# Will this change to a Trainium2 kernel pass its check?

The kernel runs 3 model parts in a row (gptneo, difft, gpt2xl) on the 8 cores of one Trainium2 chip. It is written with Tile and Bass and kept as a source tree under src/, which a build step joins into one file. The check builds it, runs it in the instruction-level simulator with the race detector on, and compares the outputs with a reference. The source before the change passes.

## The change

~~~diff
--- a/src/common/own.py
+++ b/src/common/own.py
@@ -63,27 +63,31 @@
     act.activation(out=m.ex_ln[:p, :n], in_=k.bank[7][:p, :n], func=ACT.Ln, scale=1.0 / width, bias=m.eps[:p, 0:1]).then_inc(s.ex_a, 1)
     act.wait_ge(s.ex_a, NORM * q + 2)
     act.activation(out=m.ex_rs[:p, :n], in_=m.ex_ln[:p, :n], func=ACT.Exp, scale=-0.5).then_inc(s.ex_a, 1)
-def gained(k, e, x, p, chunks, gain):
+def gained(k, e, q, x, p, chunks, gain, centred_=False):
     n = x.shape[2]
     ta = shaped(k.m.ex_ta, p, chunks, n)
-    k.pool.wait_ge(k.s.ex_v, DVE * e + 1)
-    k.pool.tensor_tensor(out=ta, in0=x, in1=gain.unsqueeze(2).to_broadcast([p, chunks, n]), op=ALU.mult).then_inc(k.s.ex_g, 1)
-def apply(k, e, q, h, p, chunks, gain, bias):
+    if centred_:
+        k.pool.wait_ge(k.s.ex_a, NORM * q + 1)
+    else:
+        k.pool.wait_ge(k.s.ex_v, DVE * e + 1)
+    src = ta if centred_ else x
+    k.pool.tensor_tensor(out=ta, in0=src, in1=gain.unsqueeze(2).to_broadcast([p, chunks, n]), op=ALU.mult).then_inc(k.s.ex_g, 1)
+def apply(k, e, q, h, p, chunks, bias):
     s, dve, m = k.s, k.dve, k.m
     n = h.shape[2]
-    over_t = lambda ap: ap.unsqueeze(2).to_broadcast([p, chunks, n])
-    ta, tb = shaped(m.ex_ta, p, chunks, n), shaped(m.ex_sq, p, chunks, n)
+    tb = shaped(m.ex_sq, p, chunks, n)
+    dve.wait_ge(s.ex_g, q + 1)
     dve.wait_ge(s.ex_a, NORM * q + 3)
-    dve.tensor_tensor(out=tb, in0=ta, in1=m.ex_rs[:p, :n].unsqueeze(1).to_broadcast([p, chunks, n]), op=ALU.mult).then_inc(s.ex_v, 2)
+    dve.tensor_tensor(
+        out=tb, in0=shaped(m.ex_ta, p, chunks, n), in1=m.ex_rs[:p, :n].unsqueeze(1).to_broadcast([p, chunks, n]), op=ALU.mult
+    ).then_inc(s.ex_v, 2)
     dve.wait_ge(s.ex_v, DVE * e + 7)
-    dve.tensor_tensor(out=ta, in0=tb, in1=over_t(gain), op=ALU.mult).then_inc(s.ex_v, 1)
-    dve.wait_ge(s.ex_v, DVE * e + 8)
-    dve.tensor_tensor(out=h, in0=ta, in1=over_t(bias), op=ALU.add).then_inc(s.ex_v, 2)
-def scaled(k, e, q, g, h, p, chunks):
+    dve.tensor_tensor(out=h, in0=tb, in1=bias.unsqueeze(2).to_broadcast([p, chunks, n]), op=ALU.add).then_inc(s.ex_v, 3)
+def scaled(k, e, q, h, p, chunks):
     s, m = k.s, k.m
     n = h.shape[2]
     ta = shaped(m.ex_ta, p, chunks, n)
-    k.dve.wait_ge(s.ex_g, g)
+    k.dve.wait_ge(s.ex_g, q + 1)
     k.dve.wait_ge(s.ex_a, NORM * q + 3)
     k.dve.tensor_tensor(out=h, in0=ta, in1=m.ex_rs[:p, :n].unsqueeze(1).to_broadcast([p, chunks, n]), op=ALU.mult).then_inc(s.ex_v, 8)
 
--- a/src/difft/exchange.py
+++ b/src/difft/exchange.py
@@ -14,13 +14,13 @@
     t0, nt = GROUPS[g][0] + 1, len(GROUPS[g])
     exchange.scatter_rows(k, src[:, :nt, :D], k.m.d_recv[:, t0 : t0 + nt, :], rx, read, A)
 def sums(k, name, x, gain):
-    own.gained(k, E[name], x, 128, C, k.m.vc2[:, gain : gain + C])
+    own.gained(k, E[name], Q[name], x, 128, C, k.m.vc2[:, gain : gain + C])
     own.sums(k, E[name], Q[name], x, 128, C, mean=False)
 def normed(k, g, name, w, rx, load):
     e, q = E[name], Q[name]
     own.rstd(k, e, q, w, 128, D, False, load)
     h, sent = own.buffer(k, q)
-    own.scaled(k, e, q, q - Q["d0"] + 1, h[:, : C * w].rearrange("p (c t) -> p c t", c=C), 128, C)
+    own.scaled(k, e, q, h[:, : C * w].rearrange("p (c t) -> p c t", c=C), 128, C)
     k.pool.wait_ge(k.s.ex_v, own.DVE * (e + 1))
     exchange.gather(k, h[:, : C * w], hT(k, g).rearrange("p r c t -> p r (c t)"), rx, sent)
 def enter_fold(k, at, n, g):
--- a/src/gpt2xl/exchange.py
+++ b/src/gpt2xl/exchange.py
@@ -9,9 +9,10 @@
     own.add(k, e, x, ps, x)
     own.sums(k, e, q, x, P, C, mean=True)
     own.centred(k, e, q, x, P, C, D)
+    own.gained(k, e, q, x, P, C, m.vc3[:, G_M : G_M + C], True)
     own.rstd(k, e, q, A, P, D, True, False)
     h, sent = own.buffer(k, q)
-    own.apply(k, e, q, h[:P, : C * A].rearrange("p (c t) -> p c t", c=C), P, C, m.vc3[:, G_M : G_M + C], m.vc3[:, B_M : B_M + C])
+    own.apply(k, e, q, h[:P, : C * A].rearrange("p (c t) -> p c t", c=C), P, C, m.vc3[:, B_M : B_M + C])
     bias = m.vc3[:, B_DOWN : B_DOWN + C].unsqueeze(2).to_broadcast([P, C, A])
     k.dve.tensor_tensor(out=x, in0=x, in1=bias, op=ALU.add).then_inc(s.f_r, 1)
     k.pool.wait_ge(s.ex_v, own.DVE * (e + 1))
--- a/src/gptneo/exchange.py
+++ b/src/gptneo/exchange.py
@@ -20,7 +20,9 @@
     own.add(k, e, x, ps, x)
     own.sums(k, e, q, x, 128, C, mean=True)
 def attn_centre(k, at, n, g):
-    own.centred(k, E[f"o{g}"], Q[f"o{g}"], k.m.res[:, :, tokens(GROUPS[g])], 128, C, D)
+    e, q, x = E[f"o{g}"], Q[f"o{g}"], k.m.res[:, :, tokens(GROUPS[g])]
+    own.centred(k, e, q, x, 128, C, D)
+    own.gained(k, e, q, x, 128, C, k.m.vc1[:, G_M : G_M + C], True)
 def attn_norm(k, at, n, g, load):
     m, s = k.m, k.s
     e, q = E[f"o{g}"], Q[f"o{g}"]
@@ -28,7 +30,7 @@
     w = x.shape[2]
     own.rstd(k, e, q, w, 128, D, True, load)
     h, sent = own.buffer(k, q)
-    own.apply(k, e, q, h[:, : C * w].rearrange("p (c t) -> p c t", c=C), 128, C, m.vc1[:, G_M : G_M + C], m.vc1[:, B_M : B_M + C])
+    own.apply(k, e, q, h[:, : C * w].rearrange("p (c t) -> p c t", c=C), 128, C, m.vc1[:, B_M : B_M + C])
     bias = m.vc1[:, B_DOWN : B_DOWN + C].unsqueeze(2).to_broadcast([128, C, w])
     k.dve.tensor_tensor(out=x, in0=x, in1=bias, op=ALU.add).then_inc(s.res, 1)
     k.pool.wait_ge(s.ex_v, own.DVE * (e + 1))
--- a/src/gptneo/ffn.py
+++ b/src/gptneo/ffn.py
@@ -8,25 +8,30 @@
 UP = M // 2
 def hidden(k, g):
     return (k.m.hid0, k.m.hid1, k.m.hid2)[g]
-def up(k, at, n, g, j):
-    m, s, pe, act = k.m, k.s, k.pe, k.act
+def up(k, at, n, g, j, i):
+    if i == 0:
+        at["up", g] = n
+        n += 1
+    m, s, pe, act, slot = k.m, k.s, k.pe, k.act, at["up", g]
     h = hT(k, g)
     nt = len(GROUPS[g])
     w = nt * 128
-    b = n % G
-    if j == 0:
+    b = slot % G
+    if i == 0 and j == 0:
         pe.wait_ge(getattr(s, f"ag_h{g}"), 16)
-    if g == 0 and j == 0:
-        landed(pe, k, J["up0"])
-        landed(pe, k, J["up1"])
-    pe.wait_ge(s.gfree[b], n // G)
-    for i in range(2):
-        col = (2 * j + i) * 128
-        out = k.bank[b][:, i * w : i * w + w].rearrange("p (r t) -> p r t", r=8)
-        for c in range(C):
-            last = pe.matmul(out, m.up[:, c, col : col + 128], h[:, :, c, :], start=c == 0, stop=c == C - 1)
+        if g == 0:
+            landed(pe, k, J["up0"])
+            landed(pe, k, J["up1"])
+    if i == 0:
+        pe.wait_ge(s.gfree[b], slot // G)
+    col = (2 * j + i) * 128
+    out = k.bank[b][:, i * w : i * w + w].rearrange("p (r t) -> p r t", r=8)
+    for c in range(C):
+        last = pe.matmul(out, m.up[:, c, col : col + 128], h[:, :, c, :], start=c == 0, stop=c == C - 1)
+    if i == 0:
+        return n
     last.then_inc(s.gfull[b], 1)
-    act.wait_ge(s.gfull[b], n // G + 1)
+    act.wait_ge(s.gfull[b], slot // G + 1)
     for i in range(2):
         c = 2 * j + i
         last = act.activation(
@@ -35,8 +40,7 @@
             func=ACT.Gelu_apprx_tanh, bias=m.vc1[:, B_UP + c : B_UP + c + 1],
         )
     last.then_inc(s.gfree[b], 1)
-    at["up", g] = n
-    return n + 1
+    return n
 def down(k, at, n, x, u):
     m, s, pe = k.m, k.s, k.pe
     i, cb = u // 4, u % 4
--- a/src/schedule.py
+++ b/src/schedule.py
@@ -69,12 +69,13 @@
         n = go(k, at, n, *steps)
     return n
 def feed(k, at, n):
-    up, down = (lambda g, j: (ffn.up, g, j)), (lambda g, u: (ffn.down, g, u))
+    half, down = (lambda g, j, i: (ffn.up, g, j, i)), (lambda g, u: (ffn.down, g, u))
+    up = lambda g, *js: [half(g, j, i) for j in js for i in range(2)]
     n = go(
-        k, at, n, (attn.scores, 4), up(0, 0), (attn.weights, 4), (exchange.attn_fold, 1), (attn.mix, 4), (exchange.attn_centre, 1), (oproj.tile, 4),
-        (load, lambda k, end: dplan.attention_loads(k, end) + xplan.query_loads(k, end), ("o", 4)), (exchange.attn_norm, 1, True), up(0, 1), up(0, 2),
-        (exchange.attn_fold, 2), up(0, 3), (exchange.attn_centre, 2), up(1, 0), (exchange.attn_norm, 2, True),
-        *(up(1, j) for j in range(1, 4)), *(up(2, j) for j in range(4)),
+        k, at, n, (attn.scores, 4), *up(0, 0), (attn.weights, 4), (attn.mix, 4), (oproj.tile, 4),
+        (load, lambda k, end: dplan.attention_loads(k, end) + xplan.query_loads(k, end), ("o", 4)), half(0, 1, 0), (exchange.attn_fold, 1), half(0, 1, 1),
+        (exchange.attn_centre, 1), half(0, 2, 0), (exchange.attn_norm, 1, True), half(0, 2, 1), half(0, 3, 0), (exchange.attn_fold, 2), half(0, 3, 1),
+        (exchange.attn_centre, 2), half(1, 0, 0), (exchange.attn_norm, 2, True), half(1, 0, 1), *up(1, 1, 2, 3), *up(2, *range(4)),
         (load, dplan.gate_loads, ("up", 2)),
     )
     q, kk = 0, 1
@@ -90,8 +91,8 @@
     up, down = (lambda g, c: (dffn.up, g, c)), (lambda g, u: (dffn.down, g, u))
     n = go(
         k, at, n, (dqkv.heads, 1, q), (dqkv.heads, 1, kk), (dqkv.turn, 1, q), (dqkv.values, 1), (neo_out.last,), (dex.attn_fold, 0), (dqkv.turn, 1, kk),
-        (dqkv.heads, 2, q), (rows.prepare, 0, k.m.y0T[:], E["d3"]), (dattn.scores, 1), (dex.attn_norm, 0, False), (rows.publish, 0, k.m.y0T[:]),
-        (dattn.weights, 1), (dattn.turn, 1),
+        (dqkv.heads, 2, q), (rows.prepare, 0, k.m.y0T[:], E["d3"]), (dattn.scores, 1), (dattn.weights, 1), (dattn.turn, 1),
+        (dex.attn_norm, 0, False), (rows.publish, 0, k.m.y0T[:]),
         (dqkv.heads, 2, kk), (dattn.scores, 2), (dattn.mix, 1), (dqkv.turn, 2, q), (dqkv.values, 2), (load, xplan.first_keys, ("dv", 2)),
         (dattn.weights, 2), (dattn.out, 1), (doproj.tile, 1), (dattn.turn, 2), (dqkv.turn, 2, kk), (dattn.mix, 2), up(0, 0), (dattn.out, 2),
         (doproj.tile, 2), up(0, 1), (own.fetch,), (dattn.scores, 3), up(0, 2), up(0, 3), (dattn.weights, 3), (dattn.turn, 3), down(0, 0),
@@ -104,12 +105,11 @@
         (load, xplan.up_load), up(1, 2), up(1, 3), (xattn.mix,), (load, xplan.down_loads), down(1, 0), down(1, 1), down(1, 2),
         (xblocks.oproj,), *(down(1, u) for u in range(3, 6)), (xex.attn_out,), up(2, 0), (rows.arrived, 0), (dex.fold_out, 1), up(2, 1), up(2, 2),
         (rows.prepare, 1, k.m.y1T[:, :, :48], E["e1"]), (rows.publish, 1, k.m.y1T[:, :, :48]), up(2, 3), (xblocks.up,), *(down(2, u) for u in range(3)),
-        (rows.arrived, 1),
     )
 def gpt2xl(k, at, n):
     last, y2 = k.m.y1T[:, :, 48:], k.m.y2T[:]
     go(
-        k, at, n, (xblocks.down,), (dex.fold_out, 2), (rows.prepare, 2, last, E["e2"]), (rows.publish, 2, last), (xex.fold_out,),
+        k, at, n, (xblocks.down,), (rows.arrived, 1), (dex.fold_out, 2), (rows.prepare, 2, last, E["e2"]), (rows.publish, 2, last), (xex.fold_out,),
         (rows.prepare, 3, y2, E["x1"]), (rows.publish, 3, y2), (rows.arrived, 2), (rows.arrived, 3),
     )
 
~~~

## Review

The diff moves the gain multiplication of own.apply to Pool in own.gained, gives own.apply a wait for ex_g, changes the ex_g count that own.scaled awaits, cuts ffn.up in two halves, and reorders schedule steps. What do the functions of src/common/own.py wait for and increment before the change?

~~~text
$ cat -n src/common/own.py | sed -n '1,80p'
1	from src.common.chunks import chunk
2	from src.common.ctx import ACT, ALU, AX
3	PE, DVE, NORM = 3, 10, 3
4	TABLE = "natural_log_exp_and_others"
5	def fetch(k, at, n):
6	    k.act.preload_act_table_set(TABLE)
7	def buffer(k, q):
8	    h, sent = ((k.m.hown0, k.s.txh0), (k.m.hown1, k.s.txh1))[q % 2]
9	    if q >= 2:
10	        k.dve.wait_ge(sent, 16 * (q // 2))
11	    return h, sent
12	def fold(k, e, rx, parts, sel, width, chunks, a, alone=False):
13	    p = width // chunks
14	    pe, s = k.pe, k.s
15	    pe.wait_ge(*rx)
16	    if e:
17	        pe.wait_ge(s.ex_v, DVE * e - 3)
18	    n = len(parts)
19	    out = k.bank[7][:p, : chunks * n * a].rearrange("p (c t) -> p c t", c=chunks)
20	    for t, rows in enumerate(parts):
21	        for c in range(chunks):
22	            last = pe.matmul(out[:, c, t * a : t * a + a], chunk(rows, width, c), sel, start=True, stop=True)
23	    last.then_inc(s.ex_pe, PE if alone else 1)
24	    return out
25	def add(k, e, out, psum, res, alone=False):
26	    k.dve.wait_ge(k.s.ex_pe, PE * e + 1)
27	    k.dve.tensor_tensor(out=out, in0=res, in1=psum, op=ALU.add).then_inc(k.s.ex_v, DVE if alone else 1)
28	def shaped(t, p, chunks, n):
29	    return t[:p, : chunks * n].rearrange("p (c t) -> p c t", c=chunks)
30	def totals(k, count, p, lo, hi):
31	    k.pe.wait_ge(k.s.ex_v, count[1])
32	    k.pe.matmul(k.bank[7][:p, lo:hi], k.m.ones[:p, :p], k.m.ex_st[:p, lo:hi], start=True, stop=True).then_inc(k.s.ex_pe, count[0])
33	def sums(k, e, q, x, p, chunks, mean):
34	    s, act, dve, m = k.s, k.act, k.dve, k.m
35	    n = x.shape[2]
36	    src = x
37	    if not mean:
38	        src = shaped(m.ex_sq, p, chunks, n)
39	        act.wait_ge(s.ex_v, DVE * e + 1)
40	        act.activation(out=src, in_=x, func=ACT.Square).then_inc(s.ex_a, 1)
41	        dve.wait_ge(s.ex_a, NORM * q + 1)
42	    dve.wait_ge(s.ex_v, DVE * e + 1)
43	    dve.tensor_reduce(out=m.ex_st[:p, :n], in_=src.rearrange("p c t -> p t c"), axis=AX.X, op=ALU.add).then_inc(s.ex_v, 1)
44	def centred(k, e, q, x, p, chunks, width):
45	    s, act, dve, m = k.s, k.act, k.dve, k.m
46	    n = x.shape[2]
47	    ta, sq = shaped(m.ex_ta, p, chunks, n), shaped(m.ex_sq, p, chunks, n)
48	    totals(k, (1, DVE * e + 2), p, 0, n)
49	    dve.wait_ge(s.ex_pe, PE * e + 2)
50	    dve.tensor_scalar(out=m.ex_mm[:p, :n], in0=k.bank[7][:p, :n], scalar1=1.0 / width, scalar2=None, op0=ALU.mult).then_inc(s.ex_v, 1)
51	    dve.wait_ge(s.ex_v, DVE * e + 3)
52	    dve.tensor_tensor(out=ta, in0=x, in1=m.ex_mm[:p, :n].unsqueeze(1).to_broadcast([p, chunks, n]), op=ALU.subtract).then_inc(s.ex_v, 1)
53	    act.wait_ge(s.ex_v, DVE * e + 4)
54	    act.activation(out=sq, in_=ta, func=ACT.Square).then_inc(s.ex_a, 1)
55	    dve.wait_ge(s.ex_a, NORM * q + 1)
56	    dve.tensor_reduce(out=m.ex_st[:p, :n], in_=sq.rearrange("p c t -> p t c"), axis=AX.X, op=ALU.add).then_inc(s.ex_v, 1)
57	def rstd(k, e, q, n, p, width, mean, load):
58	    s, act, m = k.s, k.act, k.m
59	    totals(k, (1, DVE * e + 5) if mean else (2, DVE * e + 2), p, 0, n)
60	    if load:
61	        fetch(k, None, None)
62	    act.wait_ge(s.ex_pe, PE * e + 3)
63	    act.activation(out=m.ex_ln[:p, :n], in_=k.bank[7][:p, :n], func=ACT.Ln, scale=1.0 / width, bias=m.eps[:p, 0:1]).then_inc(s.ex_a, 1)
64	    act.wait_ge(s.ex_a, NORM * q + 2)
65	    act.activation(out=m.ex_rs[:p, :n], in_=m.ex_ln[:p, :n], func=ACT.Exp, scale=-0.5).then_inc(s.ex_a, 1)
66	def gained(k, e, x, p, chunks, gain):
67	    n = x.shape[2]
68	    ta = shaped(k.m.ex_ta, p, chunks, n)
69	    k.pool.wait_ge(k.s.ex_v, DVE * e + 1)
70	    k.pool.tensor_tensor(out=ta, in0=x, in1=gain.unsqueeze(2).to_broadcast([p, chunks, n]), op=ALU.mult).then_inc(k.s.ex_g, 1)
71	def apply(k, e, q, h, p, chunks, gain, bias):
72	    s, dve, m = k.s, k.dve, k.m
73	    n = h.shape[2]
74	    over_t = lambda ap: ap.unsqueeze(2).to_broadcast([p, chunks, n])
75	    ta, tb = shaped(m.ex_ta, p, chunks, n), shaped(m.ex_sq, p, chunks, n)
76	    dve.wait_ge(s.ex_a, NORM * q + 3)
77	    dve.tensor_tensor(out=tb, in0=ta, in1=m.ex_rs[:p, :n].unsqueeze(1).to_broadcast([p, chunks, n]), op=ALU.mult).then_inc(s.ex_v, 2)
78	    dve.wait_ge(s.ex_v, DVE * e + 7)
79	    dve.tensor_tensor(out=ta, in0=tb, in1=over_t(gain), op=ALU.mult).then_inc(s.ex_v, 1)
80	    dve.wait_ge(s.ex_v, DVE * e + 8)
~~~

The lines show own.apply waiting for ex_a at NORM*q+3 and, up to line 80, for ex_v at DVE*e+8; its last increment of 2, seen in the diff, leads to DVE*e+10. own.gained increments ex_g once. Hazards opened: ex_g counts against q+1, ex_ta overwritten by Pool, gfull slots in ffn.up, tile lifetimes after the schedule reorder, Pool order. The diff alters attn_centre and attn_norm of the gptneo exchange. What engines, waits and counts do the lines of src/gptneo/exchange.py give around them?

~~~text
$ cat -n src/gptneo/exchange.py | sed -n '1,60p'
1	from src.common import exchange, own, rows
2	from src.common.ctx import ALU
3	from src.gptneo.config import A, B_DOWN, B_M, C, D, G_M, GROUPS
4	from src.order import E, Q
5	def tokens(tiles):
6	    return slice(tiles[0] * A, (tiles[-1] + 1) * A)
7	def send(k, tiles, x, n, rx):
8	    rows.complete(k.pool, k, n)
9	    src, read = exchange.buffer(k, x)
10	    t0, nt = tiles[0], len(tiles)
11	    exchange.scatter_rows(k, src[:, :nt, :], k.m.recv[:, t0 : t0 + nt, :], rx, read, A)
12	def attn_fold(k, at, n, g):
13	    m, s = k.m, k.s
14	    e, q = E[f"o{g}"], Q[f"o{g}"]
15	    x = m.res[:, :, tokens(GROUPS[g])]
16	    if e == 0:
17	        k.pe.wait_ge(s.res, 2)
18	        k.dve.wait_ge(s.res, 2)
19	    ps = own.fold(k, e, (getattr(s, f"a2a_o{g}"), exchange.SENDERS), [m.recv[:, t, :] for t in GROUPS[g]], m.sel16, D, C, A)
20	    own.add(k, e, x, ps, x)
21	    own.sums(k, e, q, x, 128, C, mean=True)
22	def attn_centre(k, at, n, g):
23	    own.centred(k, E[f"o{g}"], Q[f"o{g}"], k.m.res[:, :, tokens(GROUPS[g])], 128, C, D)
24	def attn_norm(k, at, n, g, load):
25	    m, s = k.m, k.s
26	    e, q = E[f"o{g}"], Q[f"o{g}"]
27	    x = m.res[:, :, tokens(GROUPS[g])]
28	    w = x.shape[2]
29	    own.rstd(k, e, q, w, 128, D, True, load)
30	    h, sent = own.buffer(k, q)
31	    own.apply(k, e, q, h[:, : C * w].rearrange("p (c t) -> p c t", c=C), 128, C, m.vc1[:, G_M : G_M + C], m.vc1[:, B_M : B_M + C])
32	    bias = m.vc1[:, B_DOWN : B_DOWN + C].unsqueeze(2).to_broadcast([128, C, w])
33	    k.dve.tensor_tensor(out=x, in0=x, in1=bias, op=ALU.add).then_inc(s.res, 1)
34	    k.pool.wait_ge(s.ex_v, own.DVE * (e + 1))
35	    exchange.gather(k, h[:, : C * w], hT(k, g).rearrange("p r c t -> p r (c t)"), getattr(s, f"ag_h{g}"), sent)
36	def hT(k, g):
37	    return (k.m.hT0, k.m.hT1, k.m.hT2)[g][:]
~~~

The diff reorders the schedule lists for feed, the difft part and gpt2xl. What does src/schedule.py hold before the change, and how does go thread n through the steps?

~~~text
$ cat -n src/schedule.py | sed -n '1,80p'
1	from src import layout, sections
2	from src.common import consts, own, rows, stream
3	from src.common.ctx import G
4	from src.difft import attn as dattn
5	from src.difft import exchange as dex
6	from src.difft import ffn as dffn
7	from src.difft import oproj as doproj
8	from src.difft import plan as dplan
9	from src.difft import prep as dprep
10	from src.difft import qkv as dqkv
11	from src.gpt2xl import attn as xattn
12	from src.gpt2xl import blocks as xblocks
13	from src.gpt2xl import enter as xenter
14	from src.gpt2xl import exchange as xex
15	from src.gpt2xl import keys as xkeys
16	from src.gpt2xl import plan as xplan
17	from src.gpt2xl import qkv as xqkv
18	from src.gptneo import attn, exchange, ffn, norm_in, oproj, own_in, plan, qkv
19	from src.gptneo import config as neo
20	from src.gptneo import out as neo_out
21	from src.loads import J
22	from src.order import E
23	def run(k):
24	    layout.take(k)
25	    with sections.section(k):
26	        at = {}
27	        n = front(k, at)
28	        n = feed(k, at, n)
29	        n = difft(k, at, n)
30	        gpt2xl(k, at, n)
31	        sections.finish(k)
32	    sections.store(k)
33	def go(k, at, n, *steps):
34	    for step, *args in steps:
35	        after = step(k, at, n, *args)
36	        n = n if after is None else after
37	    return n
38	def load(k, at, n, make, *slots):
39	    stream.issue(k, J, make(k, *([(k.s.gfull[at[j] % G], at[j] // G + 1)] for j in slots)))
40	def front(k, at):
41	    first, rest = plan.loads(k, consts.loads(k))
42	    stream.issue(k, J, first)
43	    k.pid = k.sp.partition_id()
44	    stream.issue(k, J, rest(dplan.small(k) + xplan.small(k)))
45	    k.act.preload_act_table_set(own.TABLE)
46	    consts.fill(k)
47	    n = go(k, at, 0, (norm_in.stats, 0))
48	    consts.build(k)
49	    n = go(k, at, n, (norm_in.scale, 0), (norm_in.turn, 0, 0), (norm_in.turn, 0, 1))
50	    for t in range(neo.T):
51	        steps = [
52	            (norm_in.stats, t + 1), (qkv.queries, t), (attn.scores, t - 1), (norm_in.scale, t + 1), (qkv.keys, t), (norm_in.turn, t + 1, 0),
53	            (attn.weights, t - 1), (qkv.values, t), (attn.mix, t - 1), (norm_in.turn, t + 1, 1), (oproj.tile, t - 1),
54	        ]
55	        steps = [s for s in steps if 0 <= s[1] < neo.T]
56	        if t == 2:
57	            steps += [(consts.vectors, i) for i in range(5)]
58	        if t == 3:
59	            steps.insert(2, (consts.settle,))
60	            steps.insert(4, (own_in.load, 0))
61	            steps.insert(8, (own_in.load, 1))
62	            steps.insert(11, (exchange.attn_fold, 0))
63	            steps.append((exchange.attn_centre, 0))
64	        if t == 4:
65	            steps = [
66	                (qkv.queries, 4), (exchange.attn_norm, 0, False), (qkv.keys, 4), (attn.scores, 3), (qkv.values, 4), (attn.weights, 3), (attn.mix, 3),
67	                (oproj.tile, 3),
68	            ]
69	        n = go(k, at, n, *steps)
70	    return n
71	def feed(k, at, n):
72	    up, down = (lambda g, j: (ffn.up, g, j)), (lambda g, u: (ffn.down, g, u))
73	    n = go(
74	        k, at, n, (attn.scores, 4), up(0, 0), (attn.weights, 4), (exchange.attn_fold, 1), (attn.mix, 4), (exchange.attn_centre, 1), (oproj.tile, 4),
75	        (load, lambda k, end: dplan.attention_loads(k, end) + xplan.query_loads(k, end), ("o", 4)), (exchange.attn_norm, 1, True), up(0, 1), up(0, 2),
76	        (exchange.attn_fold, 2), up(0, 3), (exchange.attn_centre, 2), up(1, 0), (exchange.attn_norm, 2, True),
77	        *(up(1, j) for j in range(1, 4)), *(up(2, j) for j in range(4)),
78	        (load, dplan.gate_loads, ("up", 2)),
79	    )
80	    q, kk = 0, 1
~~~

attn_centre is called for groups 0, 1 and 2 in the schedule lines seen and gfull slots are recorded in at. The diff drops the offset q - Q["d0"] + 1 in difft normed. What does src/difft/exchange.py hold around sums and normed, and which names go through them?

~~~text
$ cat -n src/difft/exchange.py | sed -n '1,65p'
1	from src.common import exchange, own, rows
2	from src.difft.config import A, C, D, G_A, G_M, GROUPS
3	from src.gptneo import out as neo_out
4	from src.order import E, Q
5	def tokens(g):
6	    return slice((GROUPS[g][0] + 1) * A, (GROUPS[g][-1] + 2) * A)
7	def hT(k, g):
8	    return (k.m.d_h0, k.m.d_h1, k.m.d_h2)[g][:]
9	def recv(k, g):
10	    return [k.m.d_recv[:, i + 1, :] for i in GROUPS[g]]
11	def send(k, g, x, n, rx):
12	    rows.complete(k.pool, k, n)
13	    src, read = exchange.buffer(k, x)
14	    t0, nt = GROUPS[g][0] + 1, len(GROUPS[g])
15	    exchange.scatter_rows(k, src[:, :nt, :D], k.m.d_recv[:, t0 : t0 + nt, :], rx, read, A)
16	def sums(k, name, x, gain):
17	    own.gained(k, E[name], x, 128, C, k.m.vc2[:, gain : gain + C])
18	    own.sums(k, E[name], Q[name], x, 128, C, mean=False)
19	def normed(k, g, name, w, rx, load):
20	    e, q = E[name], Q[name]
21	    own.rstd(k, e, q, w, 128, D, False, load)
22	    h, sent = own.buffer(k, q)
23	    own.scaled(k, e, q, q - Q["d0"] + 1, h[:, : C * w].rearrange("p (c t) -> p c t", c=C), 128, C)
24	    k.pool.wait_ge(k.s.ex_v, own.DVE * (e + 1))
25	    exchange.gather(k, h[:, : C * w], hT(k, g).rearrange("p r c t -> p r (c t)"), rx, sent)
26	def enter_fold(k, at, n, g):
27	    neo_out.fold(k, g)
28	    sums(k, f"d{g}", k.m.y0T[:, :C, tokens(g)], G_A)
29	def enter_norm(k, at, n, g, load):
30	    normed(k, g, f"d{g}", A * len(GROUPS[g]), getattr(k.s, f"ag_i{g}"), load)
31	def attn_fold(k, at, n, g):
32	    m, s = k.m, k.s
33	    e, tok = E[f"p{g}"], tokens(g)
34	    x = m.res[:, :C, tok]
35	    ps = own.fold(k, e, (getattr(s, f"a2a_p{g}"), exchange.SENDERS), recv(k, g), m.sel16, D, C, A)
36	    own.add(k, e, x, ps, m.y0T[:, :C, tok])
37	    sums(k, f"p{g}", x, G_M)
38	def attn_norm(k, at, n, g, load):
39	    normed(k, g, f"p{g}", A * len(GROUPS[g]), getattr(k.s, f"ag_f{g}"), load)
40	def fold_out(k, at, n, g):
41	    m, s = k.m, k.s
42	    e = E[f"e{g}"]
43	    t0, t1 = GROUPS[g][0] * A, (GROUPS[g][-1] + 1) * A
44	    ps = own.fold(k, e, (getattr(s, f"a2a_e{g}"), exchange.SENDERS), recv(k, g), m.sel16, D, C, A, alone=True)
45	    own.add(k, e, m.y1T[:, :, t0:t1], ps, m.res[:, :C, tokens(g)], alone=True)
~~~

The value of q decides the count that the ex_g waits need. What order do E and Q give to the exchanges in src/order.py?

~~~text
$ grep -rnE . src/order.py
1:ROWS = ("o0", "o1", "o2", "d0", "d1", "d2", "d3", "p0", "p1", "e0", "p2", "x0", "e1", "e2", "x1")
2:E = {name: i for i, name in enumerate(ROWS)}
3:Q = {name: i for i, name in enumerate(r for r in ROWS if r[0] != "e" and r not in ("d3", "x1"))}
~~~

The first part of the schedule was read to line 80. What do the remaining lines of src/schedule.py hold, in which the diff moves dex.attn_norm, rows.publish and rows.arrived?

~~~text
$ cat -n src/schedule.py | sed -n '80,116p'
80	    q, kk = 0, 1
81	    return go(
82	        k, at, n, (own.fetch,), (dprep.cut,), *(down(0, u) for u in range(4)), (dprep.tables,), *(down(1, u) for u in range(5)), (dex.enter_fold, 0), down(1, 5),
83	        (dex.enter_norm, 0, False), down(1, 6), down(1, 7), *(down(2, u) for u in range(4)), (dqkv.heads, 0, q), (dqkv.heads, 0, kk),
84	        (dqkv.turn, 0, q), (dqkv.values, 0), (dqkv.turn, 0, kk), (dex.enter_fold, 1), down(3, 0), (dattn.scores, 0), (dex.enter_norm, 1, False),
85	        down(3, 1), (dattn.weights, 0), (dattn.turn, 0), (dex.enter_fold, 2), down(3, 2), (dattn.mix, 0), (dex.enter_norm, 2, False), down(3, 3),
86	        (dattn.out, 0), (doproj.tile, 0), (load, dplan.down_load, ("dn", 3)), (load, xplan.out_load, ("do", 0)), (load, xplan.other_loads),
87	    )
88	def difft(k, at, n):
89	    q, kk = 0, 1
90	    up, down = (lambda g, c: (dffn.up, g, c)), (lambda g, u: (dffn.down, g, u))
91	    n = go(
92	        k, at, n, (dqkv.heads, 1, q), (dqkv.heads, 1, kk), (dqkv.turn, 1, q), (dqkv.values, 1), (neo_out.last,), (dex.attn_fold, 0), (dqkv.turn, 1, kk),
93	        (dqkv.heads, 2, q), (rows.prepare, 0, k.m.y0T[:], E["d3"]), (dattn.scores, 1), (dex.attn_norm, 0, False), (rows.publish, 0, k.m.y0T[:]),
94	        (dattn.weights, 1), (dattn.turn, 1),
95	        (dqkv.heads, 2, kk), (dattn.scores, 2), (dattn.mix, 1), (dqkv.turn, 2, q), (dqkv.values, 2), (load, xplan.first_keys, ("dv", 2)),
96	        (dattn.weights, 2), (dattn.out, 1), (doproj.tile, 1), (dattn.turn, 2), (dqkv.turn, 2, kk), (dattn.mix, 2), up(0, 0), (dattn.out, 2),
97	        (doproj.tile, 2), up(0, 1), (own.fetch,), (dattn.scores, 3), up(0, 2), up(0, 3), (dattn.weights, 3), (dattn.turn, 3), down(0, 0),
98	        (dex.attn_fold, 1), (own.fetch,), (dattn.mix, 3), down(0, 1), down(0, 2), (dex.attn_norm, 1, False), (xkeys.turn, 0), (dattn.out, 3),
99	        (doproj.tile, 3), *((xkeys.turn, u) for u in range(1, 6)), (dex.fold_out, 0), (xenter.send,), (load, xplan.other_keys, ("do", 3)),
100	    )
101	    return go(
102	        k, at, n, up(1, 0), (dex.attn_fold, 2), (xenter.norm, True), up(1, 1), (dex.attn_norm, 2, False), (xenter.pick,), (xqkv.project,),
103	        (load, xplan.value_load, ("xq",)), *((xkeys.turn, u) for u in range(6, 12)), (own.fetch,), (xattn.scores,), (xattn.softmax,),
104	        (load, xplan.up_load), up(1, 2), up(1, 3), (xattn.mix,), (load, xplan.down_loads), down(1, 0), down(1, 1), down(1, 2),
105	        (xblocks.oproj,), *(down(1, u) for u in range(3, 6)), (xex.attn_out,), up(2, 0), (rows.arrived, 0), (dex.fold_out, 1), up(2, 1), up(2, 2),
106	        (rows.prepare, 1, k.m.y1T[:, :, :48], E["e1"]), (rows.publish, 1, k.m.y1T[:, :, :48]), up(2, 3), (xblocks.up,), *(down(2, u) for u in range(3)),
107	        (rows.arrived, 1),
108	    )
109	def gpt2xl(k, at, n):
110	    last, y2 = k.m.y1T[:, :, 48:], k.m.y2T[:]
111	    go(
112	        k, at, n, (xblocks.down,), (dex.fold_out, 2), (rows.prepare, 2, last, E["e2"]), (rows.publish, 2, last), (xex.fold_out,),
113	        (rows.prepare, 3, y2, E["x1"]), (rows.publish, 3, y2), (rows.arrived, 2), (rows.arrived, 3),
114	    )
~~~

Names map to q 0 to 9 in program order, o0 first and x0 last, and each of these passes gained once, so q+1 fits; rows.publish and rows.arrived moved. What do prepare, publish, arrived and turn in src/common/rows.py wait for and release?

~~~text
$ cat -n src/common/rows.py | sed -n '1,75p'
1	from src.common import exchange
2	from src.common.chunks import columns
3	from src.common.ctx import ACT, BF16, G
4	def evacuate(k, n, out, width, after=()):
5	    b = n % G
6	    eng = k.dve if n % 2 else k.act
7	    for sem, value in after:
8	        eng.wait_ge(sem, value)
9	    eng.wait_ge(k.s.gfull[b], n // G + 1)
10	    src = k.bank[b][: out.shape[0], :width]
11	    if n % 2:
12	        ins = eng.tensor_copy(out=out, in_=src)
13	    else:
14	        ins = eng.activation(out=out, in_=src, func=ACT.Copy)
15	    ins.then_inc(k.s.gfree[b], 1)
16	def complete(eng, k, n):
17	    for j in (n - 1, n):
18	        eng.wait_ge(k.s.gfree[j % G], j // G + 1)
19	def turn(k, n, yT, ready, out, after=()):
20	    pe, s = k.pe, k.s
21	    p, chunks, tok = yT.shape
22	    pe.wait_ge(*ready)
23	    for c0 in range(0, chunks, 8):
24	        b = n % G
25	        pe.wait_ge(s.gfree[b], n // G)
26	        bank = k.bank[b][:].bitcast(BF16)
27	        here = min(8, chunks - c0)
28	        for j in range(here):
29	            last = pe.transpose(bank[:tok, j * p : j * p + p], yT[:, c0 + j, :], k.m.identb[:p, :p])
30	        last.then_inc(s.gfull[b], 1)
31	        eng = k.dve if n % 2 else k.act
32	        for pair in after:
33	            eng.wait_ge(*pair)
34	        eng.wait_ge(s.gfull[b], n // G + 1)
35	        copy = eng.tensor_copy if n % 2 else eng.copy
36	        src = bank[:tok, : here * p].rearrange("t (c p) -> t p c", p=p)
37	        for lo, hi, dst in columns(out[:tok, :], chunks * p, range(c0, c0 + here)):
38	            last = copy(out=dst.rearrange("t c p -> t p c"), in_=src[:, :, lo - c0 : hi - c0])
39	        last.then_inc(s.gfree[b], 1)
40	        n += 1
41	    return n
42	def prepare(k, at, n, j, yT, e):
43	    n = turn(k, n, yT, (k.s.ex_v, 10 * (e + 1)), k.m.yrow[:], [(k.s.txy, exchange.READ * j)] if j else [])
44	    at["y", j] = n - 1
45	    return n
46	def publish(k, at, n, j, yT):
47	    p, chunks, tok = yT.shape
48	    complete(k.pool, k, at["y", j])
49	    exchange.gather_rows(k, k.m.yrow[:tok, : chunks * p], k.rows[j][:, :, :], getattr(k.s, f"rx_y{j}"), k.s.txy)
50	def arrived(k, at, n, j):
51	    k.pool.wait_ge(getattr(k.s, f"rx_y{j}"), exchange.SENDERS)
52	    k.pool.nop().then_inc(getattr(k.s, f"y{j}"), 1)
~~~

At which places in src/layout.py do ex_ta, ex_sq, vc1 and vc3 lie?

~~~text
$ cat -n src/layout.py | sed -n '1,80p'
1	from src.common import arena, consts, sems
2	from src.common.ctx import BF16, F32
3	from src.difft import config as dif
4	from src.difft import plan as dplan
5	from src.gpt2xl import config as xl
6	from src.gpt2xl import plan as xplan
7	from src.gptneo import config as neo
8	from src.gptneo import plan as nplan
9	def take(k):
10	    sems.take(k)
11	    place(k)
12	    arena.banks(k)
13	    consts.views(k)
14	def place(k):
15	    k.base = (k.nc.sbuf_usable_end - k.nc.sbuf_bytes_remaining + 31) // 32 * 32
16	    part = arena.row(
17	        k, 0,
18	        ("cb", [128, consts.COLS], BF16), ("ident", [128, 128], F32), ("hsel", [128, 2], F32), ("half", [128, 2], F32), ("ones", [128, 128], F32), ("eps", [128, 1], F32),
19	        ("vc1", [128, neo.VECS], F32), ("vc2", [128, dif.VECS], F32), ("vc3", [xl.P, xl.VECS], F32), ("vc4", [128, xl.VECS4], F32), ("vc5", [xl.LAST, 1], F32),
20	        ("lamc", [dif.E, 4], F32), ("lamp", [dif.E, 2], F32), ("lame", [128, 2], F32), ("cutv", [128, 2], F32),
21	        ("x_core", [128, 8], F32), ("selown", [128, xl.A], BF16), ("x3", [128, xl.D], BF16),
22	        ("ex_sq", [128, 512], F32), ("ex_ta", [128, 512], F32), ("ex_st", [128, 32], F32), ("ex_mm", [128, 32], F32),
23	        ("ex_ln", [128, 32], F32), ("ex_rs", [128, 32], F32), ("hown0", [128, 512], BF16), ("hown1", [128, 512], BF16),
24	        ("res", [128, neo.C, neo.T * neo.A], F32), ("y0T", [128, neo.C, neo.T * neo.A], BF16),
25	    )
26	    recv = arena.row(k, part, ("part0", [128, 2, 2048], BF16), ("part1", [128, 2, 2048], BF16))
27	    arena.row(k, part, ("cst", [128, consts.COLS], F32))
28	    arena.row(
29	        k, recv + 16384,
30	        ("vb1", [128, neo.B_UP], BF16), ("vrow1", [neo.M, 128], BF16), ("vb2", [128, dif.VECS], BF16), ("lamr", [4, dif.E], BF16), ("vb3", [xl.P, xl.VECS], BF16), ("vrow4", [xl.VECS4, 128], BF16), ("vrow5", [1, xl.LAST], BF16),
31	    )
32	    gather = arena.row(k, recv, ("recv", [128, 5, 2048], BF16))
33	    arena.row(k, recv + 1024, ("d_recv", [128, 5, dif.D], BF16))
34	    arena.row(k, recv + 16384, ("x_recv", [xl.B, xl.D], BF16))
35	    front = arena.row(
36	        k, gather, ("hT0", [128, 8, 16, 32], BF16), ("hT1", [128, 8, 16, 32], BF16), ("hT2", [128, 8, 16, 16], BF16), ("hid0", [128, 8, 2, 128], BF16)
37	    )
38	    arena.row(k, gather + 12288, ("xrow", [80, 2048], BF16))
39	    arena.row(k, gather + 4096, ("d_h0", [128, 8, 12, 16], BF16))
40	    xplan.weights(k, gather + 4096, gather)
41	    arena.row(k, gather + 8192, ("d_h1", [128, 8, 12, 32], BF16))
42	    arena.row(k, gather + 16384, ("d_h2", [128, 8, 12, 16], BF16))
43	    arena.row(k, front - 4096, ("d_hid", [128, 4, 2, 128], BF16))
44	    up = nplan.front(k, front)
45	    qkv = dplan.attention(k, front)
46	    out = qkv + 24576
47	    down, end = nplan.ffn(k, up, up + 32768, out)
48	    dplan.extra(k, out + 6144)
49	    ends = [dplan.gates(k, up) - down, dplan.work(k, down) - end, xplan.matrices(k, front, qkv, out) - up, xplan.work(k, down + 12800) - end]
50	    print("layout", end, k.nc.sbuf_usable_end - k.base - end, ends)
51	    assert max(ends) <= 0
~~~

Pool now reads vc1 and vc3 in gained, where DVE read them in apply before. The constants are filled, built and settled by consts functions. What do the lines of src/common/consts.py say about vectors, settle and the engines that wait?

~~~text
$ cat -n src/common/consts.py | sed -n '20,95p'
20	        t[:, SUM + 128 * half : SUM + 128 * half + 128] = (i % 64 == j % 64) & (j // 64 == half)
21	        t[:, HSEL + half] = np.arange(128) // 64 == half
22	        t[:, HALF + half] = np.arange(128) % 32 // 16 == half
23	    return t
24	def loads(k):
25	    return [Load("cst", k.m.cst[:], k.nc.inline_tensor(table(), name="cst_table")[:, :])]
26	def views(k):
27	    m = k.m
28	    m.identb, m.maskd, m.maskf = (m.cb[:, c : c + 128] for c in (IDENT, MASK_D, MASK_F))
29	    m.sel16 = m.cb[:, SEL16 : SEL16 + 16]
30	    m.rot = m.cb[:96, ROT : ROT + 96]
31	    m.selx, m.sel6 = m.cb[:, SELX : SELX + 48], m.cb[:48, SEL6 : SEL6 + 6]
32	    m.sumsel = [m.cb[:, SUM + 128 * half : SUM + 128 * half + 128] for half in range(2)]
33	def fill(k):
34	    k.dve.memset(k.m.ones[:], 1.0)
35	    k.dve.memset(k.m.eps[:], EPS).then_inc(k.s.cst_v, 1)
36	    k.act.wait_ge(k.s.cst_v, 1)
37	def build(k):
38	    m, s, dve = k.m, k.s, k.dve
39	    landed(dve, k, J["cst"])
40	    dve.tensor_copy(out=m.ident[:], in_=m.cst[:, IDENT : IDENT + 128])
41	    dve.tensor_copy(out=m.hsel[:], in_=m.cst[:, HSEL : HSEL + 2])
42	    dve.tensor_copy(out=m.half[:], in_=m.cst[:, HALF : HALF + 2])
43	    dve.tensor_copy(out=m.cb[:], in_=m.cst[:]).then_inc(s.cst_v, 1)
44	    for eng in (k.pe, k.act, k.pool):
45	        eng.wait_ge(s.cst_v, 2)
46	    for v in ("g_a", "b_a"):
47	        landed(dve, k, J[v])
48	    dve.tensor_copy(out=m.vc1[:, :32], in_=m.vb1[:, :32]).then_inc(s.cst_v, 1)
49	    for eng in (k.act, dve):
50	        eng.wait_ge(s.cst_v, 3)
51	def vectors(k, at, n, i):
52	    m, dve = k.m, k.dve
53	    if i == 0:
54	        x = [J["x_" + v] for v in ("g_a", "b_a", "b_o", "g_m", "b_m", "b_down")]
55	        for j in (*(J[f"{v}{h}"] for v in ("b_o", "g_m", "b_m", "b_down") for h in range(2)), J["d_g_a"], J["d_g_m"], *x):
56	            landed(dve, k, j)
57	        dve.tensor_copy(out=m.vc1[:, 32:96], in_=m.vb1[:, 32:])
58	        dve.tensor_copy(out=m.vc2[:], in_=m.vb2[:])
59	        dve.tensor_copy(out=m.vc3[:], in_=m.vb3[:])
60	        return
61	    rows, names, out = (
62	        (m.vrow1, ("b_up",), m.vc1[:, 96:]), (m.lamr, ("lam",), m.lamc[:]), (m.vrow4, ("x_b_q", "x_b_k", "x_b_v", "x_b_up"), m.vc4[:]),
63	        (m.vrow5, ("x_b_last",), m.vc5[:]),
64	    )[i - 1]
65	    columns(k, i, rows[:], [J[v] for v in names], out)
66	def settle(k, at, n):
67	    landed(k.dve, k, J["x_core"])
68	    k.dve.tensor_copy(out=k.m.selown[:], in_=k.m.x_core[:, : k.m.selown.shape[1]]).then_inc(k.s.cst_v, 1)
69	    for eng in (k.pe, k.act, k.pool, k.dve):
70	        eng.wait_ge(k.s.cst_v, 8)
71	def columns(k, i, rows, loaded, out):
72	    n, width = rows.shape
73	    for j in loaded:
74	        landed(k.pe, k, j)
75	    if i > 1:
76	        k.pe.wait_ge(k.s.cst_v, 2 + i)
77	    ps = k.bank[7][:].bitcast(BF16)[:width, :n]
78	    k.pe.transpose(ps, rows, k.m.identb[:n, :n]).then_inc(k.s.cst_pe, 1)
79	    k.dve.wait_ge(k.s.cst_pe, i)
80	    k.dve.tensor_copy(out=out, in_=ps).then_inc(k.s.cst_v, 1)
~~~

consts.settle makes Pool wait for cst_v 8 in the steps of t equal to 3, after the vectors, which orders vc1 to vc3 for Pool. The ffn.up step is cut in two halves. What do the whole of up and down in src/gptneo/ffn.py show about the slot, the banks and the waits?

~~~text
$ cat -n src/gptneo/ffn.py | sed -n '1,70p'
1	from src.common import exchange, rows
2	from src.common.ctx import ACT, G
3	from src.common.stream import landed
4	from src.gptneo.config import A, B_UP, C, DOWN, GROUP_OF, GROUPS, M
5	from src.gptneo.exchange import hT, send
6	from src.loads import J
7	from src.order import E
8	UP = M // 2
9	def hidden(k, g):
10	    return (k.m.hid0, k.m.hid1, k.m.hid2)[g]
11	def up(k, at, n, g, j):
12	    m, s, pe, act = k.m, k.s, k.pe, k.act
13	    h = hT(k, g)
14	    nt = len(GROUPS[g])
15	    w = nt * 128
16	    b = n % G
17	    if j == 0:
18	        pe.wait_ge(getattr(s, f"ag_h{g}"), 16)
19	    if g == 0 and j == 0:
20	        landed(pe, k, J["up0"])
21	        landed(pe, k, J["up1"])
22	    pe.wait_ge(s.gfree[b], n // G)
23	    for i in range(2):
24	        col = (2 * j + i) * 128
25	        out = k.bank[b][:, i * w : i * w + w].rearrange("p (r t) -> p r t", r=8)
26	        for c in range(C):
27	            last = pe.matmul(out, m.up[:, c, col : col + 128], h[:, :, c, :], start=c == 0, stop=c == C - 1)
28	    last.then_inc(s.gfull[b], 1)
29	    act.wait_ge(s.gfull[b], n // G + 1)
30	    for i in range(2):
31	        c = 2 * j + i
32	        last = act.activation(
33	            out=hidden(k, g)[:, c, :, :].rearrange("p t (r a) -> p r t a", a=A),
34	            in_=k.bank[b][:, i * w : i * w + w].rearrange("p (r t a) -> p r t a", r=8, t=nt),
35	            func=ACT.Gelu_apprx_tanh, bias=m.vc1[:, B_UP + c : B_UP + c + 1],
36	        )
37	    last.then_inc(s.gfree[b], 1)
38	    at["up", g] = n
39	    return n + 1
40	def down(k, at, n, x, u):
41	    m, s, pe = k.m, k.s, k.pe
42	    i, cb = u // 4, u % 4
43	    g = GROUP_OF[DOWN[x][i]]
44	    hid = hidden(k, g)[:, :, DOWN[x][i] - GROUPS[g][0], :]
45	    part, after = exchange.buffer(k, E[f"d{x}"])[0], exchange.free(k, E[f"d{x}"])
46	    b = n % G
47	    if u == 0:
48	        pe.wait_ge(s.gfree[at["up", g] % G], at["up", g] // G + 1)
49	    if x == 0 and u == 0:
50	        landed(pe, k, J["dn0"])
51	        landed(pe, k, J["dn1"])
52	    pe.wait_ge(s.gfree[b], n // G)
53	    for c in range(M):
54	        last = pe.matmul(k.bank[b][:], hid[:, c, :], m.dn[:, c, cb * 512 : cb * 512 + 512], start=c == 0, stop=c == M - 1)
55	    last.then_inc(s.gfull[b], 1)
56	    rows.evacuate(k, n, part[:, i, cb * 512 : cb * 512 + 512], 512, after)
57	    at["dn", x] = n
58	    if u == 4 * len(DOWN[x]) - 1:
59	        send(k, DOWN[x], E[f"d{x}"], n, getattr(s, f"a2a_d{x}"))
60	    return n + 1
~~~

Which lines name bank 7, G, GROUPS and the tile to group mapping, and do other readers share bank 7?

~~~text
$ grep -rnE 'bank\[7\]|^G\b|, G =|G = |GROUPS =|GROUP_OF =|DOWN =|bank\[[^b7]' src
src/gptneo/own_in.py:13:    ps = k.bank[7][:].bitcast(BF16)[:, : 8 * T * A].rearrange("p (c t) -> p c t", c=8)
src/gptneo/config.py:7:GROUPS = ((0, 1), (2, 3), (4,))
src/gptneo/config.py:8:GROUP_OF = (0, 0, 1, 1, 2)
src/gptneo/config.py:9:DOWN = ((1,), (2, 3), (4,), (0,))
src/gptneo/norm_in.py:39:        last = pe.transpose(bank[:, j * 128 : j * 128 + 128], m.xn[:].rearrange("t (p c) -> t c p", c=C)[:, c, :], m.identb[:])
src/gptneo/norm_in.py:48:        src, gain, bias = bank[:, j * 128 : j * 128 + 128], m.vc1[:, G_A + c : G_A + c + 1], m.vc1[:, B_A + c : B_A + c + 1]
src/gptneo/attn.py:15:        out = k.bank[4 + hh]
src/gptneo/attn.py:22:        dve.reduce_max(out=m.mx[:, hh : hh + 1], in_=k.bank[4 + hh][:, :w], axis=AX.X).then_inc(s.at_v, 1)
src/gptneo/attn.py:29:            out=m.p[:, hh, :w], in_=k.bank[4 + hh][:, :w], func=ACT.Exp, scale=SCALE, bias=m.nm[:, hh : hh + 1], accum_out=m.rs[:, hh : hh + 1]
src/gptneo/attn.py:41:    pT = k.bank[6][:].bitcast(BF16)
src/gptneo/qkv.py:11:        out = k.bank[n % G][:, (part * H + hh) * 128 : (part * H + hh + 1) * 128]
src/gptneo/qkv.py:29:    bank = k.bank[n % G]
src/gptneo/qkv.py:33:    act.activation(out=q[:].rearrange("p h e -> p (h e)"), in_=bank[:, : H * 128], func=ACT.Copy)
src/gptneo/qkv.py:35:        out=m.kT[:, :, t * 128 : t * 128 + 128], in_=bank[:, H * 128 :].rearrange("p (h e) -> p h e", h=H), func=ACT.Copy
src/common/ctx.py:9:G = 4
src/common/stream.py:1:RING = 12
src/common/rows.py:29:            last = pe.transpose(bank[:tok, j * p : j * p + p], yT[:, c0 + j, :], k.m.identb[:p, :p])
src/common/rows.py:36:        src = bank[:tok, : here * p].rearrange("t (c p) -> t p c", p=p)
src/common/consts.py:6:NEG = -1e30
src/common/consts.py:77:    ps = k.bank[7][:].bitcast(BF16)[:width, :n]
src/common/own.py:19:    out = k.bank[7][:p, : chunks * n * a].rearrange("p (c t) -> p c t", c=chunks)
src/common/own.py:32:    k.pe.matmul(k.bank[7][:p, lo:hi], k.m.ones[:p, :p], k.m.ex_st[:p, lo:hi], start=True, stop=True).then_inc(k.s.ex_pe, count[0])
src/common/own.py:50:    dve.tensor_scalar(out=m.ex_mm[:p, :n], in0=k.bank[7][:p, :n], scalar1=1.0 / width, scalar2=None, op0=ALU.mult).then_inc(s.ex_v, 1)
src/common/own.py:63:    act.activation(out=m.ex_ln[:p, :n], in_=k.bank[7][:p, :n], func=ACT.Ln, scale=1.0 / width, bias=m.eps[:p, 0:1]).then_inc(s.ex_a, 1)
src/difft/config.py:7:GROUPS = ((0,), (1, 2), (3,))
src/difft/config.py:8:GROUP_OF = (0, 1, 1, 2)
src/difft/attn.py:15:        out = k.bank[4 + hh]
src/difft/attn.py:20:        dve.reduce_max(out=st("mx")[:, hh : hh + 1], in_=k.bank[4 + hh][:, :w], axis=AX.X).then_inc(s.ds_v, 1)
src/difft/attn.py:28:            out=p[:, hh, :w], in_=k.bank[4 + hh][:, :w], func=ACT.Exp, scale=SCALE, bias=st("nm")[:, hh : hh + 1], accum_out=st("rs")[:, hh : hh + 1]
src/difft/attn.py:45:    pT = k.bank[6][:].bitcast(BF16)
src/difft/attn.py:94:        last = pe.transpose(bank[:E, hh * 128 : hh * 128 + 128], mixed[:, hh * E : hh * E + E], m.identb[:])
src/difft/attn.py:100:    dve.tensor_copy(out=mixT[:].rearrange("p h q -> p (h q)"), in_=bank[:E, : H * 128]).then_inc(s.gfree[b], 1)
src/difft/qkv.py:69:    swapped = k.bank[r][:E, : H * w].rearrange("p (h t) -> p h t", h=H)
src/difft/prep.py:25:    ps = k.bank[6][:].bitcast(BF16)
src/gpt2xl/attn.py:17:        out = k.bank[4 + i // 32][:, i % 32 * 16 : i % 32 * 16 + 16]
src/gpt2xl/attn.py:32:        pe.transpose(k.bank[4 + r // 4][:J2, r % 4 * 128 : r % 4 * 128 + 128], rows[:, r, :], m.ident[:])
src/gpt2xl/attn.py:36:            last = pe.matmul(k.bank[6][:J2, col : col + 2], m.kd[:, hp, u::2], m.hsel[:], start=True, stop=True)
src/gpt2xl/attn.py:42:    me = k.bank[6][:J2, :W]
src/gpt2xl/attn.py:71:    pT = k.bank[6][:].bitcast(BF16)
src/gpt2xl/attn.py:103:        out = k.bank[4][:, i // 4 * 16 : i // 4 * 16 + 16]
(45 lines in all)
~~~

GROUPS is (0,1), (2,3), (4) and own_in, consts and own use bank 7. oproj.tile 4 now stands before attn_fold 1, so a send into recv tile 4 comes before the wait for a2a_o1. What does src/gptneo/oproj.py send, for which tiles and when?

~~~text
$ cat -n src/gptneo/oproj.py | sed -n '1,50p'
1	from src.common import exchange, rows
2	from src.common.ctx import G
3	from src.common.stream import landed
4	from src.gptneo.config import GROUP_OF, GROUPS, H
5	from src.gptneo.exchange import send
6	from src.loads import J
7	from src.order import E
8	def tile(k, at, n, t):
9	    m, s, pe = k.m, k.s, k.pe
10	    g, nmix = GROUP_OF[t], at["mix", t]
11	    part = exchange.buffer(k, E[f"o{g}"])[0][:, t - GROUPS[g][0], :]
12	    after = exchange.free(k, E[f"o{g}"])
13	    mix = (m.mix0, m.mix1)[t % 2]
14	    pe.wait_ge(s.gfree[nmix % G], nmix // G + 1)
15	    if t == 0:
16	        landed(pe, k, J["wo"])
17	    for cb in range(4):
18	        b = (n + cb) % G
19	        pe.wait_ge(s.gfree[b], (n + cb) // G)
20	        for hh in range(H):
21	            last = pe.matmul(k.bank[b][:], mix[:, hh, :], m.wo[:, hh, cb * 512 : cb * 512 + 512], start=hh == 0, stop=hh == H - 1)
22	        last.then_inc(s.gfull[b], 1)
23	        rows.evacuate(k, n + cb, part[:, cb * 512 : cb * 512 + 512], 512, after)
24	    at["o", t] = n + 3
25	    if t == GROUPS[g][-1]:
26	        send(k, GROUPS[g], E[f"o{g}"], n + 3, getattr(s, f"a2a_o{g}"))
27	    return n + 4
~~~

ex_ta passes between Pool and other engines through ex_a, ex_g and ex_v.

## Verdict

1. own.gained now also multiplies ex_ta in place on Pool for o0-o2 and x0. Act's Square (own.py 54) reads ex_ta before its inc to NORM*q+1, which Pool awaits; apply awaits ex_g q+1. Later uncentred Pool writes await ex_v DVE*e+1, behind DVE's reads; later centred ones await ex_a NORM*q+1, behind a Square that awaits ex_v DVE*e+4.
2. order.py gives q 0-9 in schedule order, each with one gained, so q+1 fits.
3. apply still counts 5+2+3=10; fold's DVE*e-3 still meets +7, after Act read bank 7.
4. vc1 and vc3: consts.settle (69-70) holds Pool for cst_v 8, after DVE's copies.
5. Halved up: fold and norm stand between the two halves of an up, centre between two ups; all three use bank 7 and take no slot, while G is 4. gfull rises after the second half.
6. oproj.tile 4 now precedes the a2a_o1 wait. Its send fills recv tile 4, whose bytes from recv+16384 held vb1 and vrow tiles. Each gather for the ag_h0 wait in up(0,0) follows that core's DVE writes of h. GROUPS keeps tiles 2, 3 apart from 4.
7. publish keeps yrow, and prepare 1 awaits txy.
8. Weightiest: Pool's ex_a wait beside later Act increments. Act's stream is the likely sole source, like Pool's old ex_v wait; the detector's rule was not read, so this stays open but small.

Forecast: passes.

## The check

~~~text
tile_stack_gptneo_difft_gpt2xl.py: 41 modules, 1825 lines
Relative error of output 0 in the simulator: 4.185e-03
Relative error of output 1 in the simulator: 6.024e-03
Relative error of output 2 in the simulator: 7.269e-03
1 passed
~~~

## What the pass rests on

The check passed, with relative errors of 4.185e-03, 6.024e-03 and 7.269e-03, and it does not show why. Step 1 of the verdict rests on Pool awaiting Act before it overwrites ex_ta. Does the kernel fail when Pool awaits just the DVE write of ex_ta?

In own.gained with centred_ set, Pool's wait for ex_a NORM*q+1 keeps the in-place gain multiplication of ex_ta behind Act's Square, which reads ex_ta for the variance. With a wait for ex_v DVE*e+4 instead, Pool still follows the DVE subtraction that writes ex_ta, but nothing orders its overwrite after Act's read. Both engines then start on the same increment, a write after read without order, which the race detector should report as a RaceCondition between Act and Pool on ex_ta.

~~~diff
--- a/src/common/own.py
+++ b/src/common/own.py
@@ -67,7 +67,7 @@
     n = x.shape[2]
     ta = shaped(k.m.ex_ta, p, chunks, n)
     if centred_:
-        k.pool.wait_ge(k.s.ex_a, NORM * q + 1)
+        k.pool.wait_ge(k.s.ex_v, DVE * e + 4)
     else:
         k.pool.wait_ge(k.s.ex_v, DVE * e + 1)
     src = ta if centred_ else x
~~~

A data race: the race detector should raise RaceCondition on ex_ta between Act's Square read and Pool's tensor_tensor write, likely first at o0; the build itself should succeed.

~~~text
tile_stack_gptneo_difft_gpt2xl.py: 41 modules, 1825 lines
E   concourse.bass_interp.WorkerRaceCondition: Worker process crashed during simulation: 2 (exit code 1), 3 (exit code 1), 4 (exit code 1), 5 (exit code 1), 6 (exit code 1), 7 (exit code 1), 8 (exit code 1)
E   Worker 2 raised bass_rust.RaceCondition: Single-core race (core 1)
E   READ(timed_kernel/ex_ta_113) without proper synchronization with prior op WRITE(timed_kernel/ex_ta_113) which is Pool instruction #6, but this READ is only synchronized with Pool instructions through #4.
E   Prior Instruction I-1302 :  PL TensorTensor wait:S[ex_v]>=4 out=[dt.float32@timed_kernel/ex_ta_113_set:[[512, 128], [1, 512]]] in=[dt.float32@timed_kernel/ex_ta_113_set:[[512, 128], [1, 512]], dt.float32@timed_kernel/vc1_100_set+48:[[104, 128], [1, 16], [0, 32]]] op=AluOpType.mult  update:S[ex_g]++1 layer=timed_kernel
E   Current Instruction I-1298 : ACT Activation wait:S[ex_v]>=4 out=[dt.float32@timed_kernel/ex_sq_112_set:[[512, 128], [1, 512]]] in=[dt.float32@timed_kernel/ex_ta_113_set:[[512, 128], [1, 512]], 0, 1, 0] func=ActivationFunctionType.Square  update:S[ex_a]++1 layer=timed_kernel
E   Prior WRITE AP: PhysicalAccessPattern(ap=[[512, 128], [1, 512]], offset=0, dtype=dt.float32, dynamic_ap_info=None, memref='timed_kernel/ex_ta_113', memsetref='timed_kernel/ex_ta_113_set', shape_register=None, bass_ap=None)
E   Current READ AP: PhysicalAccessPattern(ap=[[512, 128], [1, 512]], offset=0, dtype=dt.float32, dynamic_ap_info=None, memref='timed_kernel/ex_ta_113', memsetref='timed_kernel/ex_ta_113_set', shape_register=None, bass_ap=None)
E   Shadow view of prior WRITE:538
E   Shadow view of current READ:538
E   Prior Instruction Traceback:
E     File "test_sim_stack_gptneo_difft_gpt2xl.py", line 1161, in test_tile_stack_gptneo_difft_gpt2xl
E       _rtest()
E     File "test_sim_stack_gptneo_difft_gpt2xl.py", line 867, in test_tile_stack_gptneo_difft_gpt2xl
E       _ret = tile_stack_gptneo_difft_gpt2xl_kernel(tc, ins, outs)
E     File "src/main.py:9, in tile_stack_gptneo_difft_gpt2xl_kernel
E       schedule__run(common_ctx__Ctx(tc, ins, outs))
E     File "src/schedule.py:27, in schedule__run
E       n = schedule__front(k, at)
E     File "src/schedule.py:69, in schedule__front
E       n = schedule__go(k, at, n, *steps)
E     File "src/schedule.py:35, in schedule__go
E       after = step(k, at, n, *args)
E     File "src/gptneo/exchange.py:25, in gptneo_exchange__attn_centre
E       common_own__gained(k, e, q, x, 128, gptneo_config__C, k.m.vc1[:, gptneo_config__G_M : gptneo_config__G_M + gptneo_config__C], True)
E     File "src/common/own.py:74, in common_own__gained
E       k.pool.tensor_tensor(out=ta, in0=src, in1=gain.unsqueeze(2).to_broadcast([p, chunks, n]), op=common_ctx__ALU.mult).then_inc(k.s.ex_g, 1)
E   Current Instruction Traceback:
E     File "test_sim_stack_gptneo_difft_gpt2xl.py", line 1161, in test_tile_stack_gptneo_difft_gpt2xl
E       _rtest()
E     File "test_sim_stack_gptneo_difft_gpt2xl.py", line 867, in test_tile_stack_gptneo_difft_gpt2xl
E       _ret = tile_stack_gptneo_difft_gpt2xl_kernel(tc, ins, outs)
E     File "src/main.py:9, in tile_stack_gptneo_difft_gpt2xl_kernel
E       schedule__run(common_ctx__Ctx(tc, ins, outs))
E     File "src/schedule.py:27, in schedule__run
E       n = schedule__front(k, at)
E     File "src/schedule.py:69, in schedule__front
E       n = schedule__go(k, at, n, *steps)
E     File "src/schedule.py:35, in schedule__go
E       after = step(k, at, n, *args)
E     File "src/gptneo/exchange.py:24, in gptneo_exchange__attn_centre
...
E     File "src/common/own.py:54, in common_own__centred
E       act.activation(out=sq, in_=ta, func=common_ctx__ACT.Square).then_inc(s.ex_a, 1)
E   caused by RuntimeError: in instruction I-1298: OpDebugInfo(OpDebugInfoData { op_name: None, tensorizer_id: None, filename: Some("tile_stack_gptneo_difft_gpt2xl.py"), lineno: Some(560), bass_funcname: Some("common_own__centred"), kernel_name: Some("test_tile_stack_gptneo_difft_gpt2xl:timed_kernel"), 
E   (The other workers' errors are in this exception's `raised`, and on stderr.)
1 failed
~~~

## Why

In src/common/own.py, own.gained with centred_ set multiplies ex_ta in place on Pool. Its wait for ex_a NORM*q+1 places that write after Act's Square in own.centred, which reads ex_ta and then increments ex_a. The second run bears this out: with ex_v DVE*e+4 awaited instead, Pool and Act waited on the same count, ex_v>=4 in the printed instructions, and the run ended with a RaceCondition on ex_ta. In own.apply, DVE waits for ex_g q+1 before it reads the product; no run isolates this wait, the halved ffn.up or the moved schedule steps.

Carry away: the overwrite of the centred ex_ta held where it stood behind a wait for an ex_a count that Act reaches with or after its Square, and failed where it awaited just the ex_v count that also releases that Square.

Read before the verdict: src/common/own.py:1-80, src/gptneo/exchange.py:1-60, src/schedule.py:1-80, src/difft/exchange.py:1-65, src/schedule.py:80-116, src/common/rows.py:1-75, src/layout.py:1-80, src/common/consts.py:20-95, src/gptneo/ffn.py:1-70, src/gptneo/oproj.py:1-50.
